# Will this change to a Trainium2 kernel pass its check?

The kernel runs 3 model parts in a row (fnetl, yuan, dsdec) on the 8 cores of one Trainium2 chip. It is written with Tile and Bass and kept as a source tree under src/, which a build step joins into one file. The check builds it, runs it in the instruction-level simulator with the race detector on, and compares the outputs with a reference. The source before the change passes.

## The change

~~~diff
--- a/src/dsdec/stage_ffn.py
+++ b/src/dsdec/stage_ffn.py
@@ -47,11 +47,12 @@
         dve.hold(nc.tensor, made)
         for part in range(2):
             out = a.bank(3 + part, KD // 2 * B).rearrange("p (m t) -> p m t", m=KD // 2)
-            for m in range(KD // 2):
-                for k in range(len(FT)):
-                    rows = FT[k][1]
-                    w = a["WDN"][:rows, k, cols(KD // 2 * part + m)]
-                    ins = nc.tensor.matmul(out[:, m, :], w, a["HID3"][:rows, k, :], start=k == 0, stop=k == len(FT) - 1)
+            last = len(FT) - 1
+            for m, k in [(m, k) for m in range(KD // 2) for k in range(last)] + [(m, last) for m in range(KD // 2)]:
+                w = a["WDN"][: FT[k][1], k, cols(KD // 2 * part + m)]
+                ins = nc.tensor.matmul(
+                    out[:, m, :], w, a["HID3"][: FT[k][1], k, :], start=m == k == 0, stop=k == last, skip_group_check=True
+                )
             line, engine = (act, nc.scalar) if part else (dve, nc.vector)
             copy = nc.scalar.copy if part else nc.vector.tensor_copy
             pe.hold(engine, pe.tick(ins))
--- a/src/yuan/attend.py
+++ b/src/yuan/attend.py
@@ -74,7 +74,7 @@
         return self.kit.pe.tick(ins)
 def run(kit, s):
     nc, a, pe, act, dve = kit.nc, kit.arena, kit.pe, kit.act, kit.dve
-    p, heads = Projection(kit), [Head(kit, 0), Head(kit, 1)]
+    p, heads = Projection(kit, s), [Head(kit, 0), Head(kit, 1)]
     p.raw(0)
     p.raw(1)
     p.turn(0)
--- a/src/yuan/project.py
+++ b/src/yuan/project.py
@@ -5,12 +5,13 @@
 ORDER = (("WK", 0), ("WQ", 0), ("WK", 1), ("WQ", 1))
 RAW, TURNED, VALUES = (0, 1), (2, 3), (2, 3, 4)
 class Projection:
-    def __init__(self, kit):
+    def __init__(self, kit, s):
         self.kit, a = kit, kit.arena
         self.z = a["GZ"][:].rearrange("p r (k t) -> p r k t", k=KZ)
         self.products, self.turns, self.turned, self.values_out = [], [], [], []
         by_block = a["GZC"][:].rearrange("p k (r t) -> p k r t", r=8)
         self.by_block = kit.dve.tick(kit.nc.vector.tensor_copy(by_block, self.z.rearrange("p r k t -> p k r t")))
+        s.ends(kit.dve, *a.get("GZ", "GZC"))
     def raw(self, j):
         kit, (name, head) = self.kit, ORDER[j]
         nc, a, pe, dve = kit.nc, kit.arena, kit.pe, kit.dve
--- a/src/yuan/stage_attention.py
+++ b/src/yuan/stage_attention.py
@@ -5,7 +5,7 @@
 def run(kit):
     nc, a, pe, act, dve = kit.nc, kit.arena, kit.pe, kit.act, kit.dve
     with kit.section("yuan_attention") as s:
-        kit.warm(s, 7, 5)
+        kit.warm(s, 7, 2)
         mixed = attend.run(kit, s)
         kit.stream.feed(until="WU", after=(pe, 2))
         act.hold(nc.tensor, mixed)
@@ -20,6 +20,6 @@
         s.last()
         s.ends(pe, *a.get("AB", "QK", "V", "P", "PTT", "MIX", "WO", "CB"))
         s.ends(act, *a.get("QK", "V", "P", "PTT", "MIX", "STAT"))
-        s.ends(dve, *a.get("GZ", "GZC", "AB", "COS2", "SIN2", "V", "P", "PTT", "STAT"))
+        s.ends(dve, *a.get("AB", "COS2", "SIN2", "V", "P", "PTT", "STAT"))
         s.ends_all(pe, act, dve)
 
~~~

## Review

The diff moves the ends of GZ and GZC from stage_attention.py into Projection, right after the DVE copy, drops warm from 5 to 2, and reorders matmuls in stage_ffn.py. Starting from the two tile names in the diff: which lines of src/ place GZ and GZC, write them, read them or end them?

~~~text
$ grep -rnE 'GZ|def ends|def warm|def get\b|def section' src
src/schedule.py:45:    send(gather(flat(a["ZN"]), a["GZ"][:]), to_root(a["Y0R"][:80, :], a["Y0G"][:], lambda r: a["Y0G"][:, r, :]))
src/common/section.py:13:    def ends(self, line, *tensors):
src/common/section.py:15:    def ends_all(self, *lines):
src/common/kit.py:18:    def section(self, name):
src/common/kit.py:20:    def warm(self, s, bank, microseconds):
src/common/arena.py:28:    def get(self, *names):
src/common/plan.py:78:    "GZ": ("IN", 0, (128, 8, 320), bf),
src/common/plan.py:79:    "GZC": ("IN", 5120, (128, 8, 320), bf),
src/yuan/project.py:10:        self.z = a["GZ"][:].rearrange("p r (k t) -> p r k t", k=KZ)
src/yuan/project.py:12:        by_block = a["GZC"][:].rearrange("p k (r t) -> p k r t", r=8)
src/yuan/project.py:46:            z = kit.arena["GZC"][:, k, first : first + count]
src/yuan/stage_attention.py:23:        s.ends(dve, *a.get("GZ", "GZC", "AB", "COS2", "SIN2", "V", "P", "PTT", "STAT"))
src/yuan/attend.py:84:    s.ends(pe, *a.get("GZ", "WK", "WQ"))
src/yuan/attend.py:99:    s.ends(pe, *a.get("GZC", "WV"))
~~~

The grep placed GZ at offset 0 and GZC at 5120 of region IN (plan.py lines 78-79), named in project.py lines 10, 12 and 46, with PE ends at attend.py lines 84 and 99. Following plan.py from there: which tiles share IN with GZ and GZC, and which bytes do they take?

~~~text
$ cat -n src/common/plan.py | sed -n '30,109p'
30	    "TURN3": ("K", 2368, (128, 2), bf),
31	    "COS2": ("K", 2400, (128, 320), bf),
32	    "SIN2": ("K", 3040, (128, 320), bf),
33	    "M3": ("K", 3680, (128, 128), bf),
34	    "STAT": ("K", 4064, (128, 64), f32),
35	    "LNR": ("K", 4320, (128, 160), f32),
36	    "GCR": ("K", 4960, (3, 512), bf),
37	    "QP": ("K", 5984, (128, 5, 3, 32), bf),
38	    "MASK": ("K", 7488, (128, 1), f32),
39	    "ZERO": ("K", 6976, (128, 256), bf),
40	    "X": ("A", 0, (128, 5, 1024), bf),
41	    "CD": ("A", 10240, (128, 8, 1024), bf),
42	    "SD": ("A", 26624, (128, 8, 1024), bf),
43	    "CT": ("C", 0, (128, 2, 640), bf),
44	    "X1R": ("C", 0, (128, 8, 80), f32),
45	    "CTT": ("C", 2560, (128, 5, 160), bf),
46	    "PT": ("C", 4160, (128, 8, 2, 80), bf),
47	    "XO": ("C", 6720, (128, 1024), bf),
48	    "TABF": ("C", 8768, (128, 512), f32),
49	    "VECR": ("C", 10816, (128, 128), bf),
50	    "CSN": ("C", 11584, (80, 2, 4, 64), bf),
51	    "Y0R": ("C", 13120, (128, 1024), bf),
52	    "H1": ("C", 15360, (128, 4, 640), bf),
53	    "WU1": ("D", 0, (128, 8, 512), bf),
54	    "WD1": ("D", 8192, (128, 4, 1024), bf),
55	    "FOLD": ("H", 0, (128, 4, 256), bf),
56	    "VS": ("W1", 0, (128, 8, 80), f32),
57	    "CV": ("W2", 0, (128, 8, 80), f32),
58	    "SQ": ("W2", 2560, (128, 8, 80), bf),
59	    "X1B0": ("W2", 3840, (128, 4, 80), bf),
60	    "X1B1": ("W2", 4480, (128, 4, 80), bf),
61	    "VB": ("W7", 0, (128, 8, 80), bf),
62	    "Y0T": ("W8", 0, (128, 8, 80), bf),
63	    "Y0G": ("F", 0, (80, 8, 1024), bf),
64	    "SUM0": ("H", 2048, (128, 8, 320), bf),
65	    "SUM1": ("H", 7168, (128, 8, 320), bf),
66	    "OUT0": ("OUT", 0, (128, 8, 320), bf),
67	    "OUT1": ("OUT", 5120, (128, 8, 320), bf),
68	    "IN0": ("IN", 0, (128, 8, 320), bf),
69	    "IN1": ("IN", 5120, (128, 8, 320), bf),
70	    "WG": ("A", 0, (128, 16, 688), bf),
71	    "WU": ("A", 22016, (128, 16, 688), bf),
72	    "WQ": ("B", 0, (128, 16, 256), bf),
73	    "WK": ("B", 8192, (128, 16, 256), bf),
74	    "WV": ("B", 16384, (128, 16, 256), bf),
75	    "WO": ("B", 24576, (128, 2, 2048), bf),
76	    "WDN": ("C", 0, (128, 6, 2048), bf),
77	    "ZN": ("W12", 0, (128, 8, 40), bf),
78	    "GZ": ("IN", 0, (128, 8, 320), bf),
79	    "GZC": ("IN", 5120, (128, 8, 320), bf),
80	    "PTT": ("D", 0, (128, 2, 3, 320), bf),
81	    "V": ("D", 3840, (128, 3, 256), bf),
82	    "P": ("D", 5376, (128, 2, 3, 320), bf),
83	    "QK": ("D", 9216, (128, 4, 320), bf),
84	    "AB": ("D", 11776, (128, 2, 2, 320), bf),
85	    "MIX": ("D", 14336, (128, 2, 320), bf),
86	    "X2": ("W1", 0, (128, 16, 40), f32),
87	    "GT": ("W2", 0, (128, 2, 2, 320), bf),
88	    "RATE": ("W7", 0, (128, 8, 40), f32),
89	    "SQ2": ("W2", 2560, (128, 16, 40), bf),
90	    "H2T0": ("W2", 3840, (128, 8, 40), bf),
91	    "H2T1": ("W2", 4480, (128, 8, 40), bf),
92	    "HID": ("W6", 0, (128, 6, 320), bf),
93	    "SG": ("W9", 0, (128, 2, 320), bf),
94	    "Y1T0": ("W8", 0, (128, 8, 40), bf),
95	    "Y1T1": ("W8", 640, (128, 8, 40), bf),
96	    "Y1G0": ("D", 0, (40, 8, 1024), bf),
97	    "Y1G1": ("B", 0, (40, 8, 1024), bf),
98	    "Y1R0": ("W11", 0, (128, 1024), bf),
99	    "Y1R1": ("W11", 2048, (128, 1024), bf),
100	    "XM": ("W11", 0, (128, 16, 24), bf),
101	    "P24": ("W7", 0, (128, 2, 8, 24), bf),
102	    "WG3": ("A", 0, (128, 16, 684), bf),
103	    "WU3": ("A", 21888, (128, 16, 684), bf),
104	    "LATT": ("B", 0, (128, 4, 3, 1024), bf),
105	    "ROTT": ("B", 24576, (128, 3, 1024), bf),
106	    "WQ3": ("D", 0, (128, 16, 384), bf),
107	    "WKV": ("D", 12288, (128, 16, 72), bf),
108	    "LAT": ("F", 0, (128, 3, 8, 512), bf),
109	    "ROT": ("F", 24576, (128, 3, 8, 64), bf),
~~~

Still from the first grep, which named section.py lines 13 and 15 for ends and ends_all: what does an end record, does it take the tick current at the call, and does a later end by the same engine replace or add to it?

~~~text
$ cat -n src/common/section.py | sed -n '1,60p'
1	class Section:
2	    def __init__(self, kit, name):
3	        self.kit, self.done = kit, {}
4	        self.guard = kit.tc.tile_critical(name=name, done=self.done)
5	    def __enter__(self):
6	        for line in self.kit.lines:
7	            line.n = 0
8	        self.kit.arena.touched.clear()
9	        self.kit.arena.used.clear()
10	        self.kit.stream.enter(self)
11	        self.guard.__enter__()
12	        return self
13	    def ends(self, line, *tensors):
14	        self.at(line.sem, line.n, tensors)
15	    def ends_all(self, *lines):
16	        for line in lines:
17	            self.ends(line, *(self.kit.arena.banks[i] for i in sorted(self.kit.arena.touched)))
18	    def at(self, sem, value, tensors):
19	        self.done.setdefault((sem, value), []).extend(t[:] for t in tensors)
20	    def last(self):
21	        for line in self.kit.lines:
22	            if line.n:
23	                line.chain()
24	                line.tick(line.engine.nop())
25	                self.at(line.sem, line.n, ())
26	    def __exit__(self, *exc):
27	        listed = {t.name for tensors in self.done.values() for t in tensors}
28	        missing = {name for name in self.kit.arena.used if self.kit.arena.placed[name].name not in listed}
29	        assert exc[0] or not missing, f"done= leaves out {sorted(missing)}: the section would drain"
30	        for line in self.kit.lines:
31	            assert exc[0] or not line.n or (line.sem, line.n) in self.done, "last() is missing"
32	        return self.guard.__exit__(*exc)
~~~

The lines gave IN0 and IN1 the bytes of GZ and GZC, and section.py line 14 records the end at the engine's current count line.n. From the attend.py hunk and its ends at lines 84 and 99: what do PE and DVE do around those ends, and which hold orders the PE reads of GZ and GZC?

~~~text
$ cat -n src/yuan/attend.py | sed -n '70,125p'
70	        a, out = self.kit.arena, self.kit.arena.bank(MIXED[self.head], T)
71	        for j, (first, rows) in enumerate(TT):
72	            v = a["V"][:rows, j, 128 * self.head : 128 * self.head + 128]
73	            ins = self.kit.nc.tensor.matmul(out[:, first:], v, a["PTT"][:rows, self.head, j, : T - first], start=j == 0, stop=j == 2)
74	        return self.kit.pe.tick(ins)
75	def run(kit, s):
76	    nc, a, pe, act, dve = kit.nc, kit.arena, kit.pe, kit.act, kit.dve
77	    p, heads = Projection(kit), [Head(kit, 0), Head(kit, 1)]
78	    p.raw(0)
79	    p.raw(1)
80	    p.turn(0)
81	    p.raw(2)
82	    p.turn(1)
83	    p.raw(3)
84	    s.ends(pe, *a.get("GZ", "WK", "WQ"))
85	    p.turn(2)
86	    act.hold(nc.tensor, p.turned[1])
87	    heads[0].score()
88	    heads[0].maxima()
89	    heads[0].exponentials()
90	    p.turn(3)
91	    act.hold(nc.tensor, p.turned[3])
92	    dve.hold(nc.tensor, p.products[3])
93	    heads[1].score()
94	    heads[1].maxima()
95	    dve.hold(nc.tensor, p.by_block)
96	    full = [p.values(0), p.values(1)]
97	    act.hold(nc.tensor, heads[0].raised[0])
98	    full.append(p.values(2))
99	    s.ends(pe, *a.get("GZC", "WV"))
100	    heads[0].normalise()
101	    heads[1].exponentials()
102	    p.values_leave(0, full[0], act, nc.scalar)
103	    p.values_leave(1, full[1], dve, nc.vector)
104	    p.values_leave(2, full[2], dve, nc.vector)
105	    act.hold(nc.tensor, heads[0].raised[1])
106	    kit.warm(s, 5, 1)
107	    full = heads[0].turn()
108	    turned = heads[0].turned_leave(full, act, nc.scalar)
109	    heads[1].normalise()
110	    act.hold(nc.tensor, heads[1].raised[1])
111	    kit.warm(s, 0, 0.6)
112	    act.hold(nc.tensor, turned)
113	    for line, count in p.values_out:
114	        line.hold(nc.tensor, count)
115	    mixed = heads[0].mix()
116	    full = heads[1].turn()
117	    turned = heads[1].turned_leave(full, dve, nc.vector)
118	    kit.warm(s, 0, 0.6)
119	    pe.hold(nc.scalar, mixed)
120	    act.tick(nc.scalar.copy(a["MIX"][:, 0, :], a.bank(MIXED[0], T)))
121	    dve.hold(nc.tensor, turned)
122	    pe.hold(nc.scalar, heads[1].mix())
123	    kit.warm(s, 0, 0.4)
124	    return act.tick(nc.scalar.copy(a["MIX"][:, 1, :], a.bank(MIXED[1], T)))
~~~

The same lines left open who reads GZ and GZC after the DVE copy. From the project.py hunk: does any DVE instruction after the copy touch GZ or GZC, and what does PE wait for before it reads GZC?

~~~text
$ cat -n src/yuan/project.py | sed -n '1,60p'
1	from concourse import mybir
2	from src.common.constants import TURN_Y
3	from src.yuan.config import KZ, SCALE, T, TT
4	MULT = mybir.AluOpType.mult
5	ORDER = (("WK", 0), ("WQ", 0), ("WK", 1), ("WQ", 1))
6	RAW, TURNED, VALUES = (0, 1), (2, 3), (2, 3, 4)
7	class Projection:
8	    def __init__(self, kit):
9	        self.kit, a = kit, kit.arena
10	        self.z = a["GZ"][:].rearrange("p r (k t) -> p r k t", k=KZ)
11	        self.products, self.turns, self.turned, self.values_out = [], [], [], []
12	        by_block = a["GZC"][:].rearrange("p k (r t) -> p k r t", r=8)
13	        self.by_block = kit.dve.tick(kit.nc.vector.tensor_copy(by_block, self.z.rearrange("p r k t -> p k r t")))
14	    def raw(self, j):
15	        kit, (name, head) = self.kit, ORDER[j]
16	        nc, a, pe, dve = kit.nc, kit.arena, kit.pe, kit.dve
17	        if j >= 2:
18	            dve.hold(nc.tensor, self.products[j - 2])
19	        out = a.bank(RAW[j % 2], T)
20	        for k in range(KZ):
21	            w = a[name][:, k, 128 * head : 128 * head + 128]
22	            ins = nc.tensor.matmul(out, w, self.z[:, :, k, :], start=k == 0, stop=k == KZ - 1)
23	        pe.hold(nc.vector, pe.tick(ins))
24	        if j >= 2:
25	            pe.hold(nc.vector, self.turns[j - 2])
26	        ab = a["AB"][:, j % 2]
27	        nc.vector.tensor_tensor(ab[:, 0, :], out, a["COS2"][:], MULT)
28	        self.products.append(dve.tick(nc.vector.tensor_tensor(ab[:, 1, :], out, a["SIN2"][:], MULT)))
29	    def turn(self, j):
30	        kit = self.kit
31	        nc, a, pe, act, dve = kit.nc, kit.arena, kit.pe, kit.act, kit.dve
32	        if j >= 2:
33	            act.hold(nc.tensor, self.turned[j - 2])
34	        dve.hold(nc.tensor, self.products[j])
35	        out, ab = a.bank(TURNED[j % 2], T), a["AB"][:, j % 2]
36	        nc.tensor.matmul(out, a["CB"][:, :128], ab[:, 0, :], start=True, stop=False)
37	        ins = nc.tensor.matmul(out, a["CB"][:, TURN_Y : TURN_Y + 128], ab[:, 1, :], start=False, stop=True)
38	        self.turns.append(pe.tick(ins))
39	        pe.hold(nc.scalar, self.turns[j])
40	        scale = SCALE if ORDER[j][0] == "WQ" else 1.0
41	        self.turned.append(act.tick(nc.scalar.mul(a["QK"][:, j, :], out, scale)))
42	    def values(self, i):
43	        kit, (first, count) = self.kit, TT[i]
44	        out = kit.arena.bank(VALUES[i], 256, rows=count)
45	        for k in range(KZ):
46	            z = kit.arena["GZC"][:, k, first : first + count]
47	            ins = kit.nc.tensor.matmul(out, z, kit.arena["WV"][:, k, :], start=k == 0, stop=k == KZ - 1)
48	        return kit.pe.tick(ins)
49	    def values_leave(self, i, full, line, engine):
50	        kit, count = self.kit, TT[i][1]
51	        copy = kit.nc.scalar.copy if line is kit.act else kit.nc.vector.tensor_copy
52	        kit.pe.hold(engine, full)
53	        self.values_out.append((line, line.tick(copy(kit.arena["V"][:count, i, :], kit.arena.bank(VALUES[i], 256, rows=count)))))
54	def keys(kit, head):
55	    return kit.arena["QK"][:, ORDER.index(("WK", head)), :]
56	def queries(kit, head):
57	    return kit.arena["QK"][:, ORDER.index(("WQ", head)), :]
~~~

The plan.py lines gave WDN at offset 0 of region C, and its matmuls change order in the diff. From the stage_ffn.py hunk: which tiles fill out and HID3, and what does each part wait for before and after its matmuls?

~~~text
$ cat -n src/dsdec/stage_ffn.py | sed -n '1,80p'
1	from concourse import mybir
2	from src.common import norm
3	from src.common.layout import cols
4	from src.dsdec import small_norm
5	from src.dsdec.config import B, FT, KD
6	ACTF, MULT = mybir.ActivationFunctionType, mybir.AluOpType.mult
7	def run(kit):
8	    nc, a, pe, act, dve = kit.nc, kit.arena, kit.pe, kit.act, kit.dve
9	    with kit.section("dsdec_ffn") as s:
10	        ident, total = a["CB"][:, :128], a.bank(0, KD * B)
11	        nc.tensor.matmul(total, ident, a["X3T"][:], start=True, stop=False)
12	        kit.warm(s, 4, 3)
13	        for r in range(8):
14	            ins = nc.tensor.matmul(total, ident, a["GO"][:, r, :], start=False, stop=r == 7)
15	        x4 = total.rearrange("p (m t) -> p m t", m=KD)
16	        pe.hold(nc.vector, pe.tick(ins))
17	        scaled = small_norm.scaled(kit, s, x4, "dsdec_g_m")
18	        dve.hold(nc.scalar, scaled)
19	        dve.hold(nc.tensor, scaled)
20	        gates, ups = ([a.bank(bank, 3 * B).rearrange("p (m t) -> p m t", m=3) for bank in banks] for banks in ((1, 6), (2, 7)))
21	        tail, full = FT[5][1], []
22	        for m, (first, count) in enumerate(FT):
23	            at = 64 if count == tail else 0
24	            outs = (gates[m // 3][:count, m % 3, :], "WG3"), (ups[m // 3][at : at + count, m % 3, :], "WU3")
25	            for k in range(KD):
26	                for out, name in outs:
27	                    ins = nc.tensor.matmul(out, a[name][:, k, first : first + count], a["H3T"][:, k, :], start=k == 0, stop=k == KD - 1)
28	            if m == 0:
29	                known, rate = small_norm.rate(kit, x4, a.bank(5, B))
30	                nc.scalar.preload_act_table(ACTF.Silu)
31	                act.hold(nc.vector, known)
32	                dve.tick(nc.vector.tensor_copy(a["X4"][:], x4))
33	            if m % 3 == 2:
34	                full.append(pe.tick(ins))
35	        dve.chain()
36	        for half, rows, at, m in ((0, 128, 0, slice(0, 3)), (1, 128, 0, slice(0, 2)), (1, tail, 64, slice(2, 3))):
37	            pe.hold(nc.vector, full[half])
38	            blocks, count = slice(m.start + 3 * half, m.stop + 3 * half), m.stop - m.start
39	            gate, up, gated = a["GT3"][:rows, 0, blocks, :], a["GT3"][:rows, 1, blocks, :], a["SG3"][:rows, blocks, :]
40	            over = norm.over(rate[:rows], count)
41	            dve.hold(nc.scalar, dve.tick(nc.vector.tensor_tensor(gate, gates[half][:rows, m, :], over, MULT)))
42	            dve.tick(nc.vector.tensor_tensor(up, ups[half][at : at + rows, m, :], over, MULT))
43	            act.hold(nc.vector, act.tick(nc.scalar.activation(gated, gate, ACTF.Silu)))
44	            dve.chain()
45	            made = dve.tick(nc.vector.tensor_tensor(a["HID3"][:rows, blocks, :], gated, up, MULT))
46	        s.ends(pe, a["H3T"])
47	        dve.hold(nc.tensor, made)
48	        for part in range(2):
49	            out = a.bank(3 + part, KD // 2 * B).rearrange("p (m t) -> p m t", m=KD // 2)
50	            for m in range(KD // 2):
51	                for k in range(len(FT)):
52	                    rows = FT[k][1]
53	                    w = a["WDN"][:rows, k, cols(KD // 2 * part + m)]
54	                    ins = nc.tensor.matmul(out[:, m, :], w, a["HID3"][:rows, k, :], start=k == 0, stop=k == len(FT) - 1)
55	            line, engine = (act, nc.scalar) if part else (dve, nc.vector)
56	            copy = nc.scalar.copy if part else nc.vector.tensor_copy
57	            pe.hold(engine, pe.tick(ins))
58	            line.tick(copy(a[f"FS{part}"][:], out))
59	            s.ends(line, a[f"FS{part}"])
60	        s.last()
61	        s.ends(pe, *a.get("X3T", "GO", "CB", "SQ3", "ONES_B", "WG3", "WU3", "HID3", "WDN"))
62	        s.ends(act, *a.get("SQ3", "LNR", "EPS", "SG3", "GT3"))
63	        s.ends(dve, *a.get("X4", "H3T", "LNR", "VECB", "SG3", "GT3", "HID3"))
64	        s.ends_all(pe, act, dve)
~~~

The first grep named kit.py line 20 for warm, whose third argument falls from 5 to 2 in the diff. What does warm issue, does it count on a semaphore, and what does section in this file do?

~~~text
$ cat -n src/common/kit.py | sed -n '1,70p'
1	from src.common.arena import Arena
2	from src.common.exchange import Exchange
3	from src.common.lines import Line
4	from src.common.section import Section
5	from src.common.stream import Stream
6	class Kit:
7	    def __init__(self, tc, ins, outs):
8	        self.tc, self.nc, self.ins, self.outs = tc, tc.nc, ins, outs
9	        nc = tc.nc
10	        self.pe = Line(tc, nc.tensor, "pe")
11	        self.act = Line(tc, nc.scalar, "act")
12	        self.dve = Line(tc, nc.vector, "dve")
13	        self.pool = Line(tc, nc.gpsimd, "pool")
14	        self.lines = (self.pe, self.act, self.dve, self.pool)
15	        self.arena = Arena(nc)
16	        self.stream = Stream(tc)
17	        self.exchange = Exchange(tc)
18	    def section(self, name):
19	        return Section(self, name)
20	    def warm(self, s, bank, microseconds):
21	        nc, zero = self.nc, self.arena["ZERO"]
22	        for _ in range(round(microseconds / 0.11)):
23	            ins = nc.tensor.matmul(self.arena.bank(bank, 256), zero[:, :128], zero[:], start=True, stop=True)
24	        self.pe.tick(ins)
25	        s.ends(self.pe, zero)
~~~

The reads showed that start now comes once per bank, at m = k = 0 (diff), that HID3 rows only bound the contraction, and that warm gives one PE tick (kit.py line 24). Following skip_group_check, IN0 and IN1, KD and B: where else is the single start used, what sizes hold, and who reuses IN?

~~~text
$ grep -rnE 'skip_group_check|start=[^Tk]|IN\{|"IN[01]|IN0|IN1|^(KD|B|KD, B|B, KD)\b|^[A-Z, ]*\bKD\b.* = |^FT|def (bank|tick|hold|chain|cols)|self\.n\b|return self\.banks' src
src/schedule.py:29:    halves = (gather(flat(kit.arena[f"{name}{part}"]), kit.arena[f"IN{part}"][:]) for part in range(2))
src/schedule.py:48:    with kit.exchange.over(*a.get("SUM0", "SUM1", "IN0", "IN1", "RATE")):
src/schedule.py:55:    rows = [scatter(a[f"OUT{part}"][:], a[f"IN{part}"][:]) for part in range(2)]
src/schedule.py:78:    send(*(to_root(flat(a[f"FS{part}"]), a[f"IN{part}"][:], lambda r, part=part: a[f"IN{part}"][:, r, 0:192]) for part in range(2)))
src/common/norm.py:11:        ins = kit.nc.tensor.matmul(total, kit.arena["ONES_B"][:], src[:, m, :], start=first and m == 0, stop=last and m == blocks - 1)
src/common/arena.py:30:    def bank(self, i, cols, *, rows=128, at=0, dtype=mybir.dt.float32):
src/common/lines.py:5:        self.n = 0
src/common/lines.py:6:    def tick(self, instruction):
src/common/lines.py:8:        self.n += 1
src/common/lines.py:9:        return self.n
src/common/lines.py:10:    def hold(self, engine, count=None):
src/common/lines.py:11:        engine.wait_ge(self.sem, self.n if count is None else count)
src/common/lines.py:12:    def chain(self):
src/common/lines.py:13:        self.engine.wait_ge(self.sem, self.n)
src/common/stream.py:47:    def hold(self, engine, *keys):
src/common/plan.py:68:    "IN0": ("IN", 0, (128, 8, 320), bf),
src/common/plan.py:69:    "IN1": ("IN", 5120, (128, 8, 320), bf),
src/common/layout.py:2:def cols(block):
src/common/fold.py:10:        ins = nc.tensor.matmul(a.bank(bank, 320), a["CB"][:, :128], got[:, r, :], start=first and r == 0, stop=r == 7)
src/fnetl/config.py:3:KD, KT = D // 128, T // 128
src/fnetl/stage_ffn.py:31:        got = a[f"IN{part}"][:].rearrange("p r (k t) -> p r k t", k=4)
src/fnetl/stage_ffn.py:37:                        start=part == 0 and k == 0, stop=part == 1 and k == 3,
src/fnetl/stage_ffn.py:86:        s.ends(pe, *a.get("IN0", "IN1", "WU1"))
src/fnetl/dft.py:27:                start=i == 0 and m % 3 == 0, stop=i == KT - 1, skip_group_check=True,
src/fnetl/dft.py:50:            value(m), a["XO"][:80, cols(m)], ident[:80, :80], start=m % 4 == 0, stop=False, skip_group_check=True
src/fnetl/dft.py:62:                    value(m), a[place][:, k, cols(m)], pt[:, k, c, :], start=False, stop=last, skip_group_check=True
src/dsdec/stage_enter.py:9:                ins = nc.tensor.matmul(total, a["CB"][:, :128], a[f"GX{part}"][:, r, :], start=r == 0, stop=r == 7)
src/dsdec/config.py:1:B, D, HEADS, LATENT, TURNED, PAST = 24, 2048, 16, 512, 64, 1024
src/dsdec/config.py:3:KD = D // 128
src/dsdec/config.py:8:FT = [(128 * m, min(128, HID - 128 * m)) for m in range(6)]
src/dsdec/stage_out.py:24:                ins = nc.tensor.matmul(out[:, m, :], a["WO3"][:, head, cols(m)], a["MX3"][:, head, :], start=head == 0, stop=head == 1)
src/dsdec/stage_ffn.py:14:            ins = nc.tensor.matmul(total, ident, a["GO"][:, r, :], start=False, stop=r == 7)
src/dsdec/stage_finish.py:11:                ins = nc.tensor.matmul(total, a["CB"][:, :128], a[f"IN{part}"][:, r, 0:192], start=r == 0, stop=r == 7)
src/dsdec/stage_finish.py:22:        s.ends(pe, *a.get("IN0", "IN1", "CB", "Y2T"))
src/dsdec/small_norm.py:17:        ins = nc.tensor.matmul(total, a["SQ3"][:, m, :], a["ONES_B"][:, 0:1], start=m == 0, stop=m == KD - 1)
src/dsdec/stage_attend.py:91:            ins = nc.tensor.matmul(out, p, lat, start=t == 0, stop=t == TILES)
src/yuan/config.py:3:KD = D // 128
src/yuan/config.py:7:FT = [(128 * m, min(128, HID - 128 * m)) for m in range(6)]
src/yuan/project.py:37:        ins = nc.tensor.matmul(out, a["CB"][:, TURN_Y : TURN_Y + 128], ab[:, 1, :], start=False, stop=True)
src/yuan/stage_ffn.py:11:        parts = [a[f"IN{part}"][:].rearrange("p r (k t) -> p r k t", k=KD // 2) for part in range(2)]
(47 lines in all)
~~~

The grep answered sizes and reuse: KD = 2048 // 128 = 16 and B = 24, so out spans 8 * 24 * 4 = 768 bytes; schedule.py lines 29, 48, 55 and 78 touch IN0 or IN1; dft.py lines 27 and 50 start once per group. From those dft.py lines: in which loop order do later blocks write without start, and into which bank?

~~~text
$ cat -n src/fnetl/dft.py | sed -n '10,66p'
10	    hold(nc.tensor, "CT0", "CT1")
11	    turned = a.bank(0, 800, dtype=mybir.dt.bfloat16)
12	    for i in range(KT):
13	        for c in range(2):
14	            at = 80 * (2 * i + c)
15	            ins = nc.tensor.transpose(turned[:, at : at + 80], a["CT"][:80, c, 128 * i : 128 * i + 128], ident[:80, :80])
16	    pe.hold(nc.vector, pe.tick(ins))
17	    ct_ready = dve.tick(nc.vector.tensor_copy(ctt[:].rearrange("p i t -> p (i t)"), turned))
18	    dve.hold(nc.tensor, ct_ready)
19	    full = {}
20	    for i in range(KT):
21	        if i % 2 == 0:
22	            hold(nc.tensor, f"X{i}")
23	        for m in range(KD):
24	            bank, at = BANK_OF[m]
25	            ins = nc.tensor.matmul(
26	                a.bank(bank, 160, at=at), a["X"][:, i, cols(m)], ctt[:, i, :],
27	                start=i == 0 and m % 3 == 0, stop=i == KT - 1, skip_group_check=True,
28	            )
29	            if i == KT - 1 and (m % 3 == 2 or m == KD - 1):
30	                full[bank] = pe.tick(ins)
31	    ready = {}
32	    for bank, count in full.items():
33	        line, engine = (act, nc.scalar) if bank % 2 else (dve, nc.vector)
34	        first, blocks = 3 * (bank - 1), min(3, KD - 3 * (bank - 1))
35	        both = a.bank(bank, 160 * blocks).rearrange("p (m c t) -> p m c t", m=blocks, c=2)
36	        pe.hold(engine, count)
37	        if line is act:
38	            nc.scalar.copy(pt[:, first : first + blocks, 0, :], both[:, :, 0, :])
39	            ins = nc.scalar.mul(pt[:, first : first + blocks, 1, :], both[:, :, 1, :], -1.0)
40	        else:
41	            nc.vector.tensor_copy(pt[:, first : first + blocks, 0, :], both[:, :, 0, :])
42	            ins = nc.vector.tensor_scalar_mul(pt[:, first : first + blocks, 1, :], both[:, :, 1, :], -1.0)
43	        ready[bank] = (line, line.tick(ins))
44	    meanwhile()
45	    def value(m):
46	        return a.bank(V_BANKS[m // 4], ROWS, at=ROWS * (m % 4))
47	    hold(nc.tensor, "XO")
48	    for m in range(KD):
49	        nc.tensor.matmul(
50	            value(m), a["XO"][:80, cols(m)], ident[:80, :80], start=m % 4 == 0, stop=False, skip_group_check=True
51	        )
52	    for k in range(KD):
53	        if k % 3 == 0:
54	            line, count = ready[BANK_OF[k][0]]
55	            line.hold(nc.tensor, count)
56	        for c, place in enumerate(("CD", "SD")):
57	            if k % 2 == 0:
58	                hold(nc.tensor, f"{place}{k}")
59	            last = k == KD - 1 and c == 1
60	            for m in range(KD):
61	                ins = nc.tensor.matmul(
62	                    value(m), a[place][:, k, cols(m)], pt[:, k, c, :], start=False, stop=last, skip_group_check=True
63	                )
64	                if last and m % 4 == 3:
65	                    pe.tick(ins)
66	    return pe.n - 1, pe.n
~~~

The dft.py lines 23-28 write blocks m % 3 = 1 and 2 of a bank without any start of their own, right after the block that starts it, so the diff's stage_ffn.py form has a like. From schedule.py lines 29, 45, 48 and 55: which transfers next write the bytes of GZ and GZC after stage_attention?

~~~text
$ cat -n src/schedule.py | sed -n '22,82p'
22	    kit = Kit(tc, ins, outs)
23	    kit.stream.plan(fnetl_loads.plan(kit), yuan_loads.plan(kit), dsdec_loads.plan(kit))
24	    fnetl(kit)
25	    yuan(kit)
26	    dsdec(kit)
27	    assert not kit.stream.pending, kit.stream.pending[0].key
28	def gather_halves(kit, name, *more, also=()):
29	    halves = (gather(flat(kit.arena[f"{name}{part}"]), kit.arena[f"IN{part}"][:]) for part in range(2))
30	    kit.exchange.send(*halves, *more, also=also)
31	def scatter_parts(kit):
32	    kit.exchange.send(*(scatter(kit.arena[f"OUT{part}"][:], kit.arena[f"SUM{part}"][:]) for part in range(2)))
33	def store(kit, out, rows):
34	    out = out.rearrange("(r p) f -> p r f", r=8)
35	    for _ in kit.exchange.on_root([mybir.EngineType.SP]):
36	        kit.nc.sync.dma_start(out, rows)
37	def fnetl(kit):
38	    stage_rows.run(kit, kit.nc.scalar.partition_id())
39	    gather_halves(kit, "X1B")
40	    stage_ffn.run(kit)
41	    scatter_parts(kit)
42	    stage_norm.run(kit)
43	def yuan(kit):
44	    a, send = kit.arena, kit.exchange.send
45	    send(gather(flat(a["ZN"]), a["GZ"][:]), to_root(a["Y0R"][:80, :], a["Y0G"][:], lambda r: a["Y0G"][:, r, :]))
46	    prepare.turn_angles(kit, (0, 1))
47	    stage_attention.run(kit)
48	    with kit.exchange.over(*a.get("SUM0", "SUM1", "IN0", "IN1", "RATE")):
49	        scatter_parts(kit)
50	        yuan_norm.run(kit)
51	        gather_halves(kit, "H2T", gather(a["LNR"][:, 80:120], a["RATE"][:]), also=[a["Y0G"][:]])
52	    store(kit, kit.outs[0][:, :], a["Y0G"][:])
53	    yuan_ffn.run(kit)
54	    last_rows = [gather(a["P24"][:, part].rearrange("p m t -> p (m t)"), a[f"GX{part}"][:]) for part in range(2)]
55	    rows = [scatter(a[f"OUT{part}"][:], a[f"IN{part}"][:]) for part in range(2)]
56	    send(*last_rows, *rows)
57	def dsdec(kit):
58	    nc, a, send = kit.nc, kit.arena, kit.exchange.send
59	    stage_cache.prepare_weights(kit)
60	    stage_cache.turn_sequence(kit, 1)
61	    stage_cache.turn_sequence(kit, 2)
62	    stage_enter.run(kit)
63	    stage_queries.run(kit)
64	    send(scatter_tokens(a["QS"][:], a["GQ"][:]))
65	    stage_finish.run(kit, 0)
66	    rows = [to_root(a[f"Y1R{h}"][:40, :], a[f"Y1G{h}"][:], lambda r, h=h: a[f"Y1G{h}"][:, r, :]) for h in range(2)]
67	    contexts = [scatter_rows(a["CTX"][32 * b : 32 * b + 16, :], a["GC"][8 * b : 8 * b + 8]) for b in range(3)]
68	    with kit.exchange.over(a["Y1G0"], *(part.dst for part in contexts)):
69	        send(rows[0])
70	        stage_attend.run(kit)
71	        store(kit, kit.outs[1][:, :1024], a["Y1G0"][:])
72	        send(*contexts)
73	    stage_finish.run(kit, 1)
74	    stage_out.run(kit)
75	    send(gather(flat(a["OS"]), a["GO"][:]), rows[1])
76	    store(kit, kit.outs[1][:, 1024:], a["Y1G1"][:])
77	    dsdec_ffn.run(kit)
78	    send(*(to_root(flat(a[f"FS{part}"]), a[f"IN{part}"][:], lambda r, part=part: a[f"IN{part}"][:, r, 0:192]) for part in range(2)))
79	    dsdec_finish.run(kit)
80	    for part in range(2):
81	        cols = slice(1024 * part, 1024 * part + 1024)
82	        nc.sync.dma_start(kit.outs[2][:, cols], a[f"Y2R{part}"][:24, :])
~~~

Schedule.py line 48 opens exchange.over on IN0 and IN1 right after stage_attention, with gather_halves writing them at line 51. Following over from line 48 into the folder that plan.py showed: what do over and send issue, with which waits and semaphores?

~~~text
$ grep -rnE 'def (over|send|on_root|enter|__init__)|with |engine|nop|sem|wait|critical|ready|yield' src/common/exchange.py
23:    def __init__(self, tc):
24:        self.tc, self.opened, self.sems = tc, None, []
26:    def over(self, *outs):
27:        with self.tc.collective(replica_groups=CORES, shared_outs=[out[:] for out in outs], sems=len(outs)) as cc:
28:            self.opened, self.sems = cc, list(cc.sems)
29:            yield
30:            assert not self.sems, f"{len(self.sems)} sends are missing"
32:    def send(self, *parts, also=()):
34:            with self.over(*(part.dst for part in parts)):
40:        cc, parts = self.opened, [(part, self.sems.pop(0)) for part in parts]
43:            (part, arrived, cc.remote_dma_broadcast_einops(part.dst, part.src, remote_sem=arrived, **part.form))
48:            cc.wait_inc(arrived, step, acquire=[part.dst, *also], block_collective=bool(rooted))
55:            engines = get_dma_mask_from_physical(int(arm), root.phys)
57:                cc.remote_dma(part.slot(rank), part.src, remote_sem=arrived, pid=root.pnc, routing_id=root.rid, dma_engine_mask=engines)
60:                    cc.wait_inc(arrived, sum(masks_to_root(arm)), acquire=[part.dst])
61:    def on_root(self, engines):
62:        for arm in self.tc.SwitchCoreId(engines, n=ARMS):
64:                yield arm
~~~

The exchange.py lines showed that over opens tc.collective with IN0 and IN1 as shared outputs, and wait_inc acquires the destinations. Following done= from section.py line 4, tc.collective, and start with skip_group_check from the diff: what do the docs pages say of early done counts, collective entry, and one start per bank?

~~~text
$ grep -rnE 'done=|`done`|done dict|shared_outs|skip_group_check|pending.zero|zero region|start=True|start flag|in order.*(DVE|engine)|same engine' docs
(library or docs, not printed)
~~~

The docs grep pointed to 02-tile.md lines 140-147 and 02-psum.md lines 14, 105-173: a tile under several keys ends when all are reached, counts start at section entry, and one start clears the has_written bits of the bank that holds its output, on the 32-partition quadrants that the matmul writes. Tile's handling of the earlier collective entry was not opened and stays open.

## Verdict

1. The change ends GZ and GZC for DVE after the first copy, shortens warm, and gives the WDN matmuls of the dsdec FFN a single start in each of banks 3 and 4.
2. Early end: the copy (project.py line 13) reads GZ and writes GZC as DVE tick 1. The later DVE instructions in project.py read PSUM banks, COS2 and SIN2 (lines 27-28, 53), not GZ or GZC. Previously DVE's final tick guarded both.
3. PE still ends GZ after raw(3) and GZC after values(2) (attend.py lines 84, 99), and it holds by_block before values (line 95). A tile under several keys needs every key, so IN0 and IN1 (plan.py lines 68-69, the same bytes) wait for the copy and the PE reads. The overwrite is closed on those lines.
4. exchange.over (schedule.py line 48) shares IN0 and IN1, so its entry may come earlier. How Tile orders that collective was not read; a cycle there stays open, but is likely absent because neither end waits on it.
5. warm issues round(2 / 0.11) = 18 matmuls, still with one tick (kit.py lines 22-24), so later PE counts stay.
6. PSUM weighs most. out takes 8 * 24 * 4 = 768 bytes of a bank. The single start clears the bank's bits; the first write of m = 1 to 7 overwrites, later k adds. The last-k matmuls carry no start, so no sum is lost. skip_group_check covers the group check; dft.py lines 23-28 use the same form. Likely passes.

Forecast: passes.

## The check

~~~text
tile_stack_fnetl_yuan_dsdec.py: 41 modules, 1834 lines
Relative error of output 0 in the simulator: 2.731e-03
Relative error of output 1 in the simulator: 6.372e-03
Relative error of output 2 in the simulator: 7.368e-03
1 passed
~~~

## What the pass rests on

The check confirmed passes, with relative errors of 2.731e-03, 6.372e-03 and 7.368e-03, but it showed nothing on the order of the collective entry. The change delays each block's last k until all blocks have their earlier sums, so the single start weighs most. Does a start per block, in the new matmul order, spoil output 2?

The condition m == k == 0 in src/dsdec/stage_ffn.py limits the start to one matmul per bank. By 02-psum.md a start clears the has_written bits of the whole bank on the 32-partition quadrants that the matmul writes, not of its own columns alone. With start at each k == 0, the start of block m = 7 comes after the partial sums of blocks 0 to 6 and before their last k. Those last matmuls should then overwrite the partial sums instead of adding, so seven of eight blocks per bank keep the last k alone. skip_group_check likely silences any message, so only the comparison should fail, with wrong values.

~~~diff
--- a/src/dsdec/stage_ffn.py
+++ b/src/dsdec/stage_ffn.py
@@ -51,7 +51,7 @@
             for m, k in [(m, k) for m in range(KD // 2) for k in range(last)] + [(m, last) for m in range(KD // 2)]:
                 w = a["WDN"][: FT[k][1], k, cols(KD // 2 * part + m)]
                 ins = nc.tensor.matmul(
-                    out[:, m, :], w, a["HID3"][: FT[k][1], k, :], start=m == k == 0, stop=k == last, skip_group_check=True
+                    out[:, m, :], w, a["HID3"][: FT[k][1], k, :], start=k == 0, stop=k == last, skip_group_check=True
                 )
             line, engine = (act, nc.scalar) if part else (dve, nc.vector)
             copy = nc.scalar.copy if part else nc.vector.tensor_copy
~~~

Wrong values: outputs 0 and 1 should keep 2.731e-03 and 6.372e-03, while output 2 likely rises far above 7.368e-03 and fails the comparison. No race, deadlock or uninitialized read is expected.

~~~text
tile_stack_fnetl_yuan_dsdec.py: 41 modules, 1834 lines
Relative error of output 0 in the simulator: 2.731e-03
Relative error of output 1 in the simulator: 6.372e-03
Relative error of output 2 in the simulator: 3.557e-01
E   AssertionError: relative error 3.556535e-01 > 2e-2 in output 2
E   assert 0.35565349717095684 < 0.02
1 failed
~~~

## Why

In src/dsdec/stage_ffn.py the changed loop sums k = 0 to 4 block by block, then issues each block's last k, with one start per bank at m = k = 0. By 02-psum.md, on TRN2 a start clears the has_written bits, not the data, of the whole 2 KiB bank holding its output, on the 32-partition quadrants written; a matmul without start accumulates onto elements whose bit is set and replaces those whose bit is clear. With only the start condition changed to k == 0, output 2 rose from 7.368e-03 to 3.557e-01 and failed; outputs 0 and 1 kept their errors. The runs do not isolate the earlier DVE end of GZ and GZC or the shorter warm. Output 2 held where no other block's start fell in the bank between a block's first and last matmul, and failed where such starts did.

Read before the verdict: src/common/plan.py:30-109, src/common/section.py:1-60, src/yuan/attend.py:70-125, src/yuan/project.py:1-60, src/dsdec/stage_ffn.py:1-80, src/common/kit.py:1-70, src/fnetl/dft.py:10-66, src/schedule.py:22-82.
